# Will this change to a Trainium2 kernel pass its check?

The kernel runs 3 model parts in a row (pe, gru, lumina) on the 8 cores of one Trainium2 chip. It is written with Tile and Bass and kept as a source tree under src/, which a build step joins into one file. The check builds it, runs it in the instruction-level simulator with the race detector on, and compares the outputs with a reference. The source before the change passes.

## The change

~~~diff
--- a/src/common/exchange.py
+++ b/src/common/exchange.py
@@ -13,4 +13,11 @@
         body()
         n = cc.remote_dma_broadcast_einops(recv, send, remote_sem=cc.sems[0], repeat=pattern)
         return cc.wait_inc(cc.sems[0], n, acquire=[recv], block_collective=hold)
+def publish(tc, sends, wholes, stream="outputs", body=nothing):
+    with tc.collective(replica_groups=ALL, shared_outs=wholes, sems=1, stream=stream) as cc:
+        body()
+        n = 0
+        for recv, send, pattern, sizes in sends:
+            n += cc.remote_dma_broadcast_einops(recv, send, remote_sem=cc.sems[0], repeat=pattern, sizes=sizes)
+        cc.wait_inc(cc.sems[0], n, acquire=wholes)
 
--- a/src/common/first.py
+++ b/src/common/first.py
@@ -1,16 +1,15 @@
 from concourse import mybir
 from concourse.libnrt import get_dma_mask_from_physical, logical_to_physical_core_id
 from concourse.replica_groups import CoreAddress
-from src.common.exchange import ALL, nothing
+from src.common.exchange import ALL
 CORES, NODE = 8, 128
 def route(core):
     rank = core % CORES
     there = logical_to_physical_core_id(core - rank, 0)
     return rank, CoreAddress.from_physical(there), get_dma_mask_from_physical(logical_to_physical_core_id(core, 0), there)
-def to_first(tc, sends, wholes, stream, body=nothing):
+def to_first(tc, sends, wholes, stream):
     total = len(sends) * sum(bin(route(core)[2]).count("1") for core in range(CORES))
     with tc.collective(replica_groups=ALL, shared_outs=wholes, sems=1, stream=stream) as cc:
-        body()
         for arm in tc.SwitchCoreId([mybir.EngineType.Pool], n=NODE):
             rank, first, mask = route(arm.logical)
             for place, source in sends:
--- a/src/gru/drive.py
+++ b/src/gru/drive.py
@@ -6,7 +6,8 @@
 def selectors(nc, t, k, s):
     s.se.up(nc.vector.memset(t["gsel"][:, :, :], 0.0))
     s.se.wait(nc.vector, 1)
-    s.se.up(nc.vector.tensor_copy(t["gsel"][:, :, 0:16], k.ident[0:96, 0:96].rearrange("p (t i) -> p t i", t=c.STEPS)))
+    nc.vector.memset(t["gsel"][96:97, :, :], 1.0)
+    s.se.up(nc.vector.tensor_copy(t["gsel"][0:96, :, 0:16], k.ident[0:96, 0:96].rearrange("p (t i) -> p t i", t=c.STEPS)))
 def transpose_rows(nc, a, t, k, s, half):
     for q in range(4) if half == 0 else range(4, 6):
         last = nc.tensor.transpose(a.bank_bf(5, 96, at=96 * q), t["y_g"][:, 128 * q : 128 * q + 128], k.ident[0:96, 0:96])
@@ -18,30 +19,30 @@
     pe = nc.tensor
     if b == 0:
         s.xt.wait(pe, 1)
-        for ticket in tk["gb"] + tk["w_in"]:
+        for ticket in tk["w_in"]:
             stream.need(pe, ticket)
     if b in (3, 4):
         s.hm.wait(pe, 1)
         s.hl.wait(pe, 2)
     at = BLOCK * b
-    bias = t["gb_rz"][:, at : at + BLOCK] if b < 4 else t["gb_n"][:, at - 1536 : at - 1536 + BLOCK]
     out = a.bank(BANKS[b], BLOCK, rows=slice(0, 96))
-    pe.matmul(out, lhsT=t["ones"][0:1, 0:96], rhs=bias, start=True, stop=False)
     for q in range(c.K):
-        last = pe.matmul(out, lhsT=t["gxT"][:, q, :], rhs=t["w_in"][:, q, at : at + BLOCK], start=False, stop=q == c.K - 1)
+        last = pe.matmul(out, lhsT=t["gxT"][:, q, :], rhs=t["w_in"][:, q, at : at + BLOCK], start=q == 0, stop=q == c.K - 1)
     s.pb.up(last)
 def driven(t, at, w):
     return t["gdrz"][:, at : at + w] if at < 1536 else t["gdn"][:, at - 1536 : at - 1536 + w]
 def store_all(nc, a, t, s, b):
-    src, out = a.bank(BANKS[b], BLOCK, rows=slice(0, 96)), driven(t, BLOCK * b, BLOCK)
+    src, out = a.bank(BANKS[b], BLOCK, rows=slice(0, 96)), driven(t, BLOCK * b, BLOCK)[0:96]
     if b % 2:
         s.pb.wait(nc.scalar, b + 1)
         s.da.up(nc.scalar.copy(out, src))
     else:
         s.pb.wait(nc.vector, b + 1)
         s.dv.up(nc.vector.tensor_copy(out, src))
-def share(nc, a, t, s, step, gate):
+def share(nc, a, t, s, stream, tk, step, gate):
     pe = nc.tensor
+    for ticket in tk["gb"]:
+        stream.need(pe, ticket)
     (s.r, s.z, s.t2)[gate].wait(pe, step)
     s.dv.wait(pe, gate + 1)
     s.da.wait(pe, gate + 1)
--- a/src/gru/load.py
+++ b/src/gru/load.py
@@ -15,9 +15,7 @@
     return k
 def small(nc, t, ins, stream):
     sp = nc.sync
-    k = {"gb": [stream.load(sp, t["gb_rz"][:, :], ins["gru_b_in"][0:1536].partition_broadcast(1)),
-                stream.load(sp, t["gb_n"][:, :], ins["gru_b_in"][1536:2304].partition_broadcast(1))]}
-    k["gh0"] = [stream.load(sp, t["gh0"][32 * g : 32 * g + 16, :], ins["gru_h0"][:, c.W * g : c.W * g + c.W]) for g in range(c.FOLD)]
+    k = {"gh0": [stream.load(sp, t["gh0"][32 * g : 32 * g + 16, :], ins["gru_h0"][:, c.W * g : c.W * g + c.W]) for g in range(c.FOLD)]}
     k["gb_o"] = [stream.load(sp, t["gb_o"][:, :], ins["gru_b_o"][:].partition_broadcast(64))]
     k["gb_ol"] = []
     for g in range(4):
@@ -26,4 +24,7 @@
     return k
 def last_rows(nc, t, stream):
     return [stream.load(nc.sync, t["gxl"][32 * g : 32 * g + 32, :], t["y_g"][64:96, c.OUT_W * (g % 2) : c.OUT_W * (g % 2) + c.OUT_W]) for g in range(4)]
+def bias(nc, t, ins, stream):
+    return {"gb": [stream.load(nc.sync, t["gdrz"][96:97, :], ins["gru_b_in"][0:1536].partition_broadcast(1)),
+                   stream.load(nc.sync, t["gdn"][96:97, :], ins["gru_b_in"][1536:2304].partition_broadcast(1))]}
 
--- a/src/gru/plan.py
+++ b/src/gru/plan.py
@@ -3,14 +3,12 @@
     "w_in": ("B", 0, (128, 6, 2304), BF),
     "w_back": ("B", 27648, (128, 6, 2304), BF),
     "gw_o": ("B", 55296, (128, 6, 768), BF),
-    "gb_rz": ("D", 15872, (1, 1536), BF),
-    "gb_n": ("D", 25600, (1, 768), BF),
     "gtr": ("D", 27136, (128, 6, 64), BF),
     "gb_ol": ("D", 27904, (128, 384), BF),
     "gxT": ("D", 38656, (128, 6, 96), BF),
-    "gsel": ("D", 39808, (96, 6, 32), BF),
-    "gdrz": ("D", 55296, (96, 1536), BF),
-    "gdn": ("D", 19456, (96, 768), BF),
+    "gsel": ("D", 39808, (97, 6, 32), BF),
+    "gdrz": ("D", 55296, (97, 1536), BF),
+    "gdn": ("D", 19456, (97, 768), BF),
     "gh": ("D", 40960, (128, 192), F32),
     "gh0": ("D", 41728, (128, 192), BF),
     "gzh": ("D", 42112, (128, 192), BF),
--- a/src/gru/section.py
+++ b/src/gru/section.py
@@ -12,6 +12,7 @@
     done = {}
     a.used.clear()
     with tc.tile_critical(name="gru", done=done):
+        tk |= load.bias(nc, t, ins, stream)
         tk["gxl"] = load.last_rows(nc, t, stream)
         e = iter(range(mlp.M))
         down_e(nc, a, t, s, e, 8)
@@ -23,19 +24,19 @@
             drive.all_rows(nc, a, t, s, stream, tk, b)
         down_e(nc, a, t, s, e, 6)
         for gate in (0, 2, 1):
-            drive.share(nc, a, t, s, 0, gate)
+            drive.share(nc, a, t, s, stream, tk, 0, gate)
         for step in range(c.STEPS):
             for gate in (0, 2, 1):
                 recur.state_share(nc, a, t, s, stream, tk, step, gate)
             if step + 1 < c.STEPS:
-                drive.share(nc, a, t, s, step + 1, 0)
+                drive.share(nc, a, t, s, stream, tk, step + 1, 0)
                 warm(nc, a, t, 1)
-                drive.share(nc, a, t, s, step + 1, 2)
+                drive.share(nc, a, t, s, stream, tk, step + 1, 2)
             else:
                 out.early(nc, a, t, s, stream, tk)
             recur.turn_state(nc, a, t, k, s, step, "zh")
             if step + 1 < c.STEPS:
-                drive.share(nc, a, t, s, step + 1, 1)
+                drive.share(nc, a, t, s, stream, tk, step + 1, 1)
                 down_e(nc, a, t, s, e, 7)
                 warm(nc, a, t, 1 if step > 1 else 0)
             recur.turn_state(nc, a, t, k, s, step, "on")
--- a/src/lumina/out.py
+++ b/src/lumina/out.py
@@ -1,11 +1,8 @@
+from src.common import exchange
 from src.lumina import config as c
-def sends(t):
-    out = []
-    for g in range(4):
-        for n in range(2):
-            place = lambda rank, n=n, g=g: t["lout"][16 * rank : 16 * rank + 16, n, c.W * g : c.W * g + c.W]
-            out.append((place, t["ly"][32 * g + 16 * n : 32 * g + 16 * n + 16, :]))
-    return out
+def send(tc, t, body):
+    sends = [(t["lout"][:, :, c.W * g : c.W * g + c.W], t["ly"][32 * g : 32 * g + 32, :], "R (n i) f -> S (R i) n f", {"n": 2}) for g in range(4)]
+    exchange.publish(tc, sends, [t["lout"][:, :, :]], None, body)
 def store(nc, t, out, here):
     rows = out.rearrange("(n p) d -> p n d", n=2)
     nc.sync.dma_start(out=rows[:, 0, :], in_=t["lout"][:, 0, :], cond=here[0])
--- a/src/schedule.py
+++ b/src/schedule.py
@@ -58,6 +58,6 @@
         order.behind(tc, store, arrived, "output stores run beside lumina's MLP, not beside its exchanges")
     sections.feed_forward(tc, a, t, k, stream, tk)
     exchange.scatter(tc, [(t["lpr"][:, u, :], t[f"lps{u}"][:, :]) for u in range(2)], "R (S i) f -> S (R i) f")
-    to_first(tc, l_out.sends(t), [t["lout"][:, :, :]], "y2", lambda: sections.finish(tc, a, t, k))
+    l_out.send(tc, t, lambda: sections.finish(tc, a, t, k))
     l_out.store(nc, t, outs[2], (pid == 0, pid_act == 0))
 
~~~

## Review

The change moves the GRU input bias into row 96 of gdrz and gdn, deletes gb_rz and gb_n, and replaces the last to_first with a broadcast publish. Which sections does src/schedule.py run, and in what order?

~~~text
$ cat -n src/schedule.py | sed -n '1,62p'
1	from src.common import exchange, order
2	from src.common.arena import Arena
3	from src.common.consts import Consts
4	from src.common.first import to_first
5	from src.common.sems import Sems
6	from src.common.stream import Stream
7	from src.gru import out as gru_out
8	from src.gru import section as gru_section
9	from src.gru.plan import PLAN as GRU_PLAN
10	from src.lumina import attention_true_max as l_true_max
11	from src.lumina import mod, sections
12	from src.lumina import out as l_out
13	from src.lumina.plan import EARLY as LUMINA_EARLY
14	from src.lumina.plan import PLAN as LUMINA_PLAN
15	from src.pe import attention_true_max, back, front, load, mlp_section
16	from src.pe import out as pe_out
17	from src.pe.plan import PLAN as PE_PLAN
18	def run(tc, ins, outs):
19	    nc = tc.nc
20	    Sems.start()
21	    a = Arena(nc)
22	    k = Consts(tc, a)
23	    t = a.place(PE_PLAN)
24	    a.place(LUMINA_EARLY)
25	    a.place(GRU_PLAN)
26	    a.place(LUMINA_PLAN)
27	    nc.vector.memset(t["ones"][:, :], 1.0)
28	    nc.vector.memset(t["V"][:, :, 64:128], 1.0)
29	    k.early(nc)
30	    k.sums(nc)
31	    stream = Stream(tc)
32	    def before_mix():
33	        tk = front.section(tc, a, t, k, ins, stream)
34	        tc.no_sync_barrier()
35	        load.own_rows(nc, t, ins, nc.gpsimd.partition_id())
36	        attention_true_max.again(tc, a, t, k)
37	        return tk
38	    tk = exchange.scatter(tc, [(t["recv_g"][:, :, :], t["send_g"][:, :, :]), (t["recv_e"][:, :, :], t["send_e"][:, :, :])], body=before_mix)
39	    back.section(tc, a, t, k, ins, stream, tk)
40	    every = mod.gather(tc, t)
41	    mlp_section.section(tc, a, t, k, ins, stream, tk, every)
42	    tc.no_sync_barrier()
43	    pid, pid_act = nc.sync.partition_id(), nc.scalar.partition_id()
44	    y0, y1 = pe_out.buffers(nc), gru_out.buffer(nc)
45	    to_first(tc, pe_out.sends_g(t, y0[0]), [y0[0][:, :]], "y0")
46	    exchange.gather(tc, t["hn_all"][:, :, :, :], t["hn_own"][:, :, :], "R p q i -> S p R q i", hold=True,
47	                    body=lambda: gru_section.section(tc, a, t, k, ins, stream, tk, every))
48	    tc.no_sync_barrier()
49	    to_first(tc, pe_out.sends_e(t, y0[1]) + gru_out.sends(t, y1), [y0[1][:, :], y1[:, :]], "y1")
50	    flag = l_true_max.load_flag(nc, t)
51	    def before_heads():
52	        sections.attend(tc, a, t, k, stream, tk)
53	        l_true_max.again(tc, a, t, k, flag)
54	    exchange.scatter(tc, [(t["lrecv"][:, :, :, :], t["lsend"][:, :, :, :])], "R p n S i -> S p n R i", before_heads)
55	    sections.project(tc, a, t, k, stream, tk)
56	    arrived = exchange.gather(tc, t["lh2_all"][:, :, :, :], t["lh2_own"][:, :, :], "R p q i -> S p R q i")
57	    for store in (*pe_out.store(nc, y0, outs[0], pid == 0), nc.sync.dma_start(out=outs[1][:, :], in_=y1[:, :], cond=pid == 0)):
58	        order.behind(tc, store, arrived, "output stores run beside lumina's MLP, not beside its exchanges")
59	    sections.feed_forward(tc, a, t, k, stream, tk)
60	    exchange.scatter(tc, [(t["lpr"][:, u, :], t[f"lps{u}"][:, :]) for u in range(2)], "R (S i) f -> S (R i) f")
61	    to_first(tc, l_out.sends(t), [t["lout"][:, :, :]], "y2", lambda: sections.finish(tc, a, t, k))
62	    l_out.store(nc, t, outs[2], (pid == 0, pid_act == 0))
~~~

Which rows of gsel, gdrz and gdn do selectors, store_all and share in src/gru/drive.py write and read, and which waits guard them?

~~~text
$ cat -n src/gru/drive.py | sed -n '1,59p'
1	from src.gru import config as c
2	R, Z, N = 0, 1, 2
3	BLOCK, BANKS = 384, (0, 1, 2, 3, 4, 7)
4	def rows(g):
5	    return slice(32 * g, 32 * g + 32)
6	def selectors(nc, t, k, s):
7	    s.se.up(nc.vector.memset(t["gsel"][:, :, :], 0.0))
8	    s.se.wait(nc.vector, 1)
9	    s.se.up(nc.vector.tensor_copy(t["gsel"][:, :, 0:16], k.ident[0:96, 0:96].rearrange("p (t i) -> p t i", t=c.STEPS)))
10	def transpose_rows(nc, a, t, k, s, half):
11	    for q in range(4) if half == 0 else range(4, 6):
12	        last = nc.tensor.transpose(a.bank_bf(5, 96, at=96 * q), t["y_g"][:, 128 * q : 128 * q + 128], k.ident[0:96, 0:96])
13	    s.yt.up(last)
14	def store_rows(nc, a, t, s):
15	    s.yt.wait(nc.vector, 2)
16	    s.xt.up(nc.vector.tensor_copy(t["gxT"][:, :, :].rearrange("p q i -> p (q i)"), a.bank_bf(5, 576)))
17	def all_rows(nc, a, t, s, stream, tk, b):
18	    pe = nc.tensor
19	    if b == 0:
20	        s.xt.wait(pe, 1)
21	        for ticket in tk["gb"] + tk["w_in"]:
22	            stream.need(pe, ticket)
23	    if b in (3, 4):
24	        s.hm.wait(pe, 1)
25	        s.hl.wait(pe, 2)
26	    at = BLOCK * b
27	    bias = t["gb_rz"][:, at : at + BLOCK] if b < 4 else t["gb_n"][:, at - 1536 : at - 1536 + BLOCK]
28	    out = a.bank(BANKS[b], BLOCK, rows=slice(0, 96))
29	    pe.matmul(out, lhsT=t["ones"][0:1, 0:96], rhs=bias, start=True, stop=False)
30	    for q in range(c.K):
31	        last = pe.matmul(out, lhsT=t["gxT"][:, q, :], rhs=t["w_in"][:, q, at : at + BLOCK], start=False, stop=q == c.K - 1)
32	    s.pb.up(last)
33	def driven(t, at, w):
34	    return t["gdrz"][:, at : at + w] if at < 1536 else t["gdn"][:, at - 1536 : at - 1536 + w]
35	def store_all(nc, a, t, s, b):
36	    src, out = a.bank(BANKS[b], BLOCK, rows=slice(0, 96)), driven(t, BLOCK * b, BLOCK)
37	    if b % 2:
38	        s.pb.wait(nc.scalar, b + 1)
39	        s.da.up(nc.scalar.copy(out, src))
40	    else:
41	        s.pb.wait(nc.vector, b + 1)
42	        s.dv.up(nc.vector.tensor_copy(out, src))
43	def share(nc, a, t, s, step, gate):
44	    pe = nc.tensor
45	    (s.r, s.z, s.t2)[gate].wait(pe, step)
46	    s.dv.wait(pe, gate + 1)
47	    s.da.wait(pe, gate + 1)
48	    for g in range(c.FOLD):
49	        pe.matmul(a.bank(gate, c.W, rows(g)), lhsT=t["gsel"][:, step, :], rhs=driven(t, c.D * gate + c.W * g, c.W), start=True, stop=gate == 2, skip_group_check=True)
50	def first_state(nc, a, t, k, s, stream, tk):
51	    for ticket in tk["gh0"]:
52	        stream.need(nc.tensor, ticket)
53	    s.h.wait(nc.tensor, 1)
54	    s.pt.up(turn(nc, a, t["gh0"], k, True, True))
55	def turn(nc, a, part, k, start, stop):
56	    nc.tensor.matmul(a.bank(3, 128), lhsT=part[:, 0:128], rhs=k.ident, start=start, stop=stop, skip_group_check=True)
57	    for half in range(2):
58	        last = nc.tensor.matmul(a.bank(4, 128, rows=slice(64 * half, 64 * half + 64)), lhsT=part[:, 128:192], rhs=k.ident, start=start, stop=stop, skip_group_check=True)
59	    return last
~~~

The lines showed share waiting on dv and da, store_all writing all rows of a block of 384 columns, and selectors zeroing all of gsel and copying into 16 of its 32 columns, while the new row 96 fills all 32. Hazards so far: row 96 of gsel, gdrz and gdn sharing bytes with other tiles, the order of the bias DMA into gdrz and gdn, padding columns, and the broadcast. Which offsets and rows does the GRU plan give?

~~~text
$ cat -n src/gru/plan.py | sed -n '1,29p'
1	from src.common.arena import BF, F32
2	PLAN = {
3	    "w_in": ("B", 0, (128, 6, 2304), BF),
4	    "w_back": ("B", 27648, (128, 6, 2304), BF),
5	    "gw_o": ("B", 55296, (128, 6, 768), BF),
6	    "gb_rz": ("D", 15872, (1, 1536), BF),
7	    "gb_n": ("D", 25600, (1, 768), BF),
8	    "gtr": ("D", 27136, (128, 6, 64), BF),
9	    "gb_ol": ("D", 27904, (128, 384), BF),
10	    "gxT": ("D", 38656, (128, 6, 96), BF),
11	    "gsel": ("D", 39808, (96, 6, 32), BF),
12	    "gdrz": ("D", 55296, (96, 1536), BF),
13	    "gdn": ("D", 19456, (96, 768), BF),
14	    "gh": ("D", 40960, (128, 192), F32),
15	    "gh0": ("D", 41728, (128, 192), BF),
16	    "gzh": ("D", 42112, (128, 192), BF),
17	    "gon": ("D", 42496, (128, 192), BF),
18	    "ghT": ("D", 43008, (128, 6, 6, 32), BF),
19	    "gr": ("D", 45312, (128, 192), F32),
20	    "gz": ("D", 46080, (128, 192), F32),
21	    "gt": ("D", 49152, (128, 192), F32),
22	    "gn": ("D", 49920, (128, 192), F32),
23	    "glast": ("D", 50688, (128, 6, 32), BF),
24	    "gb_o": ("D", 51200, (64, 768), BF),
25	    "gom": ("D", 54272, (128, 192), F32),
26	    "gyp": ("D", 61440, (64, 768), BF),
27	    "gxl": ("D", 62976, (128, 384), BF),
28	    "gyl": ("D", 14336, (128, 384), BF),
29	}
~~~

For the overlap hazard of row 96 the pe plan matters, since its tiles come earlier in the run. Which pe tiles lie in region D over the bytes of gsel, gdrz and gdn?

~~~text
$ cat -n src/pe/plan.py | sed -n '1,65p'
1	from src.common.arena import BF, F32, I32
2	PLAN = {
3	    "x": ("A", 0, (128, 10, 1024), BF),
4	    "hT": ("A", 20480, (128, 8, 1280), BF),
5	    "wraw": ("A", 40960, (128, 3, 8, 128), BF),
6	    "wqkv": ("A", 47104, (128, 3, 8, 128), BF),
7	    "hrow0": ("A", 53248, (128, 1024), BF),
8	    "hrow1": ("A", 55296, (128, 1024), BF),
9	    "hrow2": ("D", 30720, (128, 1024), BF),
10	    "qk0": ("A", 57344, (128, 2, 1280), BF),
11	    "csrow": ("A", 62464, (128, 2, 10, 32), BF),
12	    "w_down": ("A", 0, (128, 32, 1024), BF),
13	    "w_up0": ("B", 0, (128, 8, 2048), BF),
14	    "w_up1": ("B", 32768, (128, 8, 2048), BF),
15	    "w_o": ("C", 0, (128, 8, 1024), BF),
16	    "csdup": ("D", 19456, (128, 2, 10, 128), BF),
17	    "vec": ("D", 3136, (128, 48), F32),
18	    "gain": ("D", 3328, (128, 8), F32),
19	    "bqk": ("D", 3872, (128, 2), BF),
20	    "gb_a": ("D", 3424, (128, 2, 8), BF),
21	    "mv": ("D", 3456, (128, 16, 2), F32),
22	    "rs": ("D", 3584, (128, 16), F32),
23	    "beff": ("D", 3648, (128, 4), F32),
24	    "raw": ("D", 3680, (128, 2, 12), F32),
25	    "ksm": ("D", 3776, (128, 8), F32),
26	    "fm": ("D", 3808, (128, 8), F32),
27	    "flag": ("D", 3840, (1, 1), I32),
28	    "fmx": ("D", 2912, (128, 2, 3), F32),
29	    "cosT": ("D", 4096, (128, 1280), BF),
30	    "sinT": ("D", 6656, (128, 1280), BF),
31	    "QA": ("D", 9216, (128, 1280), BF),
32	    "QB": ("D", 11776, (128, 1280), BF),
33	    "KA": ("D", 28160, (128, 1280), BF),
34	    "KB": ("D", 61440, (128, 1280), BF),
35	    "V": ("D", 14336, (128, 10, 192), BF),
36	    "bvrow": ("D", 18176, (1, 128), BF),
37	    "bvraw": ("D", 18432, (1, 128), BF),
38	    "sq0": ("D", 25600, (128, 512), BF),
39	    "sq1": ("D", 26624, (128, 512), BF),
40	    "rope_tmp": ("D", 32768, (128, 2, 512), BF),
41	    "PT": ("D", 19456, (128, 3, 1024), BF),
42	    "nmx": ("D", 27648, (128, 10, 2), BF),
43	    "rc": ("D", 30720, (128, 2, 256), F32),
44	    "cl": ("D", 32768, (128, 2, 256), F32),
45	    "send_g": ("D", 34816, (128, 8, 96), BF),
46	    "send_e": ("D", 36352, (128, 8, 64), BF),
47	    "recv_g": ("D", 37376, (128, 8, 96), BF),
48	    "recv_e": ("D", 38912, (128, 8, 64), BF),
49	    "xo_g": ("D", 39936, (96, 1024), BF),
50	    "xo_e": ("D", 41984, (128, 512), BF),
51	    "bc_g": ("D", 43008, (128, 4, 1024), BF),
52	    "bc_e": ("D", 51200, (128, 4, 512), BF),
53	    "xb_g": ("D", 55296, (96, 1024), F32),
54	    "xb_e": ("D", 59392, (128, 512), F32),
55	    "h2T": ("D", 61440, (128, 8, 160), BF),
56	    "ones": ("D", 64000, (128, 128), BF),
57	    "vrow": ("D", 64256, (48, 128), BF),
58	    "hid": ("D", 4096, (128, 32, 160), BF),
59	    "bb_g": ("D", 19456, (96, 1024), F32),
60	    "bb_e": ("D", 23552, (128, 512), F32),
61	    "h2_g": ("D", 25600, (96, 1024), BF),
62	    "h2_e": ("D", 27648, (128, 512), BF),
63	    "y_g": ("D", 28672, (96, 1024), BF),
64	    "y_e": ("D", 30720, (128, 512), BF),
65	}
~~~

The plans put gsel on recv_e's last block in row 96, gdrz over xb_g and gdn over bb_g, whose 96 rows stop short of row 96, and gdn also over csdup and PT, which have 128 rows. Where the small loads and the selectors are called decides what runs before them. Does src/pe/mlp_section.py call them, and in which critical section?

~~~text
$ cat -n src/pe/mlp_section.py | sed -n '1,52p'
1	from src.common.sems import Sems, close
2	from src.gru import drive
3	from src.gru import load as gru_load
4	from src.lumina import bound, fold, mod, tables
5	from src.lumina import load as l_load
6	from src.pe import ln_m, mlp
7	def section(tc, a, t, k, ins, stream, tk, every):
8	    nc = tc.nc
9	    s = Sems(tc, "pm", own="ge y fin", pe="mt gt bt lt lp up dn", act="ld", dve="mc bs lf lw lc fy se gm bb xm lq ls lb lf2")
10	    done = {}
11	    a.used.clear()
12	    with tc.tile_critical(name="pe_mlp", done=done):
13	        s.gm.wait(nc.sync, 1)
14	        s.bb.wait(nc.sync, 2)
15	        tk |= gru_load.small(nc, t, ins, stream)
16	        row = stream.load(nc.sync, t["modrow"][:, :], every.rearrange("r o (c p) -> (r o c) p", p=128))
17	        s.up.wait(nc.sync, mlp.M // 2)
18	        tk |= gru_load.w_in(nc, t, ins, stream)
19	        s.up.wait(nc.sync, mlp.M)
20	        tk |= gru_load.weights(nc, t, ins, stream)
21	        s.lw.wait(nc.sync, 1)
22	        s.bt.wait(nc.sync, 1)
23	        tk |= l_load.mlp_down(nc, t, ins, stream)
24	        for m in range(mlp.M):
25	            mlp.up(nc, a, t, s, stream, tk, m)
26	            if m == 24:
27	                tables.transpose(nc, a, t, k, s)
28	        s.ge.wait(nc.tensor, mlp.M - 3)
29	        fold.head_vectors(nc, a, t, k, s, stream, tk)
30	        bound.spread(nc, a, t, s)
31	        mod.columns(nc, a, t, k, s, stream, row)
32	        s.lc.wait(nc.tensor, 1)
33	        mlp.down_g(nc, a, t, s, stream, tk, 0)
34	        fold.biases(nc, a, t, s, stream, tk)
35	        mlp.down_g(nc, a, t, s, stream, tk, 1)
36	        for m in range(mlp.M):
37	            mlp.gelu(nc, a, t, s, m)
38	            if m == 14:
39	                tables.duplicate(nc, t, s, stream, tk)
40	        s.gm.up(nc.vector.memset(t["gh0"][:, :], 0.0))
41	        ln_m.prepare(nc, t, s)
42	        ln_m.residual(nc, t, s)
43	        bound.squares(nc, t, s, stream, tk)
44	        tables.store(nc, a, t, s)
45	        mod.store_columns(nc, a, t, s)
46	        fold.projections(nc, t, s, stream, tk)
47	        drive.selectors(nc, t, k, s)
48	        mlp.finish(nc, a, t, s, "g", 0)
49	        fold.store(nc, a, t, s)
50	        bound.store(nc, a, t, s)
51	        mlp.finish(nc, a, t, s, "g", 1)
52	        close(nc, a, s, done, "dve act pe", [(s.ge, ["hid", 2]), (s.y, ["y_g"])], [every])
~~~

The row 96 memset in the changed selectors carries no increment of its own. What do up, wait and close in src/common/sems.py do, and does close drain the engines?

~~~text
$ cat -n src/common/sems.py | sed -n '1,45p'
1	ENGINES = {"pe": "tensor", "act": "scalar", "dve": "vector", "pool": "gpsimd"}
2	class Sem:
3	    def __init__(self, tc, name):
4	        self.sem = tc.alloc_semaphore(name)
5	        self.n = self.base = 0
6	        self.seen = {}
7	    def rebase(self):
8	        self.base = self.n
9	        return self
10	    def count(self):
11	        return self.n - self.base
12	    def up(self, inst, by=1):
13	        inst.then_inc(self.sem, by)
14	        self.n += by
15	        return self.count()
16	    def wait(self, engine, value):
17	        key = str(engine.engine)
18	        value += self.base
19	        if value > self.base and value > self.seen.get(key, 0):
20	            engine.wait_ge(self.sem, value)
21	            self.seen[key] = value
22	class Sems:
23	    banks = {}
24	    @classmethod
25	    def start(cls):
26	        cls.banks.clear()
27	    def __init__(self, tc, section, own="", **by_engine):
28	        for name in own.split():
29	            setattr(self, name, Sem(tc, f"{section}_{name}"))
30	        for engine, names in by_engine.items():
31	            bank = self.banks.setdefault(engine, [])
32	            for i, name in enumerate(names.split()):
33	                if i == len(bank):
34	                    bank.append(Sem(tc, f"{engine}_{i}"))
35	                assert not hasattr(self, name), name
36	                setattr(self, name, bank[i].rebase())
37	def close(nc, a, s, done, engines, early=(), dram=(), most=None, late=()):
38	    named = [n for _, names in early for n in names]
39	    for sem, names in early:
40	        done[(sem.sem, sem.n)] = a.whole(*names)
41	    if most:
42	        done[(most.sem, most.n)] = a.touched(*named, *late)
43	    for e in engines.split():
44	        s.fin.up(getattr(nc, ENGINES[e]).drain(fusable=True))
45	    done[(s.fin.sem, s.fin.n)] = (a.whole(*late) if most else a.touched(*named)) + list(dram)
~~~

For the padding hazard, the GRU recurrence decides. Do recur.py's products keep rows 16 to 31 of each fold apart from rows 0 to 15?

~~~text
$ cat -n src/gru/recur.py | sed -n '1,79p'
1	from concourse import mybir
2	from src.gru import config as c
3	from src.gru.drive import N, R, Z, rows, turn
4	AF = mybir.ActivationFunctionType
5	ALU = mybir.AluOpType
6	def state_share(nc, a, t, s, stream, tk, step, gate):
7	    pe = nc.tensor
8	    if step == 0 and gate == 0:
9	        for ticket in tk["w_back"]:
10	            stream.need(pe, ticket)
11	    if gate == 0:
12	        s.hm.wait(pe, step + 1)
13	        s.hl.wait(pe, 2 * step + 2)
14	    at = c.D * gate
15	    for q in range(c.K):
16	        for g in range(c.FOLD):
17	            out = a.bank(gate, c.W, rows(g), at=c.W if gate == 2 else 0)
18	            last = pe.matmul(out, lhsT=t["ghT"][:, step, q, :], rhs=t["w_back"][:, q, at + c.W * g : at + c.W * g + c.W],
19	                             start=gate == 2 and q == 0, stop=q == c.K - 1, skip_group_check=True)
20	    (s.pr, s.pz, s.pn)[gate].up(last)
21	def gates(nc, a, t, s, step):
22	    s.pr.wait(nc.scalar, step + 1)
23	    s.t1.wait(nc.scalar, step)
24	    s.r.up(nc.scalar.activation(t["gr"][:, :], a.bank(R, c.W), AF.Sigmoid))
25	    s.pz.wait(nc.scalar, step + 1)
26	    s.om.wait(nc.scalar, step)
27	    s.z.up(nc.scalar.activation(t["gz"][:, :], a.bank(Z, c.W), AF.Sigmoid))
28	    s.t2.wait(nc.scalar, step + 1)
29	    s.on.wait(nc.scalar, step)
30	    s.n.up(nc.scalar.activation(t["gn"][:, :], t["gt"][:, :], AF.Tanh))
31	def products(nc, a, t, s, step):
32	    v = nc.vector
33	    s.r.wait(v, step + 1)
34	    s.pn.wait(v, step + 1)
35	    s.n.wait(v, step)
36	    s.t1.up(v.tensor_tensor(out=t["gt"][:, :], in0=a.bank(N, c.W, at=c.W), in1=t["gr"][:, :], op=ALU.mult))
37	    s.t1.wait(v, step + 1)
38	    s.t2.up(v.tensor_tensor(out=t["gt"][:, :], in0=a.bank(N, c.W), in1=t["gt"][:, :], op=ALU.add))
39	    s.z.wait(v, step + 1)
40	    s.h.wait(v, step + 1)
41	    s.pt.wait(v, step + 1)
42	    s.zh.up(v.tensor_tensor(out=t["gzh"][:, :], in0=t["gz"][:, :], in1=t["gh"][:, :], op=ALU.mult))
43	    s.om.up(v.tensor_scalar(t["gom"][:, :], t["gz"][:, :], -1.0, 1.0, ALU.mult, ALU.add))
44	    s.n.wait(v, step + 1)
45	    s.om.wait(v, step + 1)
46	    s.on.up(v.tensor_tensor(out=t["gon"][:, :], in0=t["gom"][:, :], in1=t["gn"][:, :], op=ALU.mult))
47	def turn_state(nc, a, t, k, s, step, which):
48	    if which == "zh":
49	        s.zh.wait(nc.tensor, step + 1)
50	        turn(nc, a, t["gzh"], k, True, False)
51	    else:
52	        s.on.wait(nc.tensor, step + 1)
53	        s.pt.up(turn(nc, a, t["gon"], k, False, True))
54	def cut(x):
55	    return x.rearrange("p (g i) -> p g i", g=c.FOLD)
56	def store_main(nc, a, t, s, n):
57	    s.pt.wait(nc.vector, n + 1)
58	    if n < c.STEPS:
59	        s.hm.up(nc.vector.tensor_copy(t["ghT"][:, n, 0:4, :], cut(a.bank(3, 128))))
60	        if n:
61	            s.on.wait(nc.vector, n)
62	            s.h.up(nc.vector.tensor_tensor(out=t["gh"][:, :], in0=t["gzh"][:, :], in1=t["gon"][:, :], op=ALU.add))
63	    else:
64	        s.hm.up(nc.vector.tensor_copy(t["glast"][:, 0:4, 16:32], cut(a.bank(3, 128))[:, :, 0:16]))
65	def store_rest(nc, a, t, s, n):
66	    s.pt.wait(nc.scalar, n + 1)
67	    for half in range(2):
68	        p = slice(64 * half, 64 * half + 64)
69	        src = cut(a.bank(4, 128, rows=p))[:, half::2, :]
70	        if n < c.STEPS:
71	            s.hl.up(nc.scalar.copy(t["ghT"][p, n, 4:6, :], src))
72	        else:
73	            s.hl.up(nc.scalar.copy(t["glast"][p, 4:6, 16:32], src[:, :, 0:16]))
74	def keep(nc, t, s, n):
75	    s.hm.wait(nc.gpsimd, n + 1)
76	    s.hl.wait(nc.gpsimd, 2 * n + 2)
77	    src = t["ghT"][:, n, :, 0:16]
78	    out = t["gtr"][:, :, 16 * n - 16 : 16 * n] if n < 5 else t["glast"][:, :, 0:16]
79	    s.kp.up(nc.gpsimd.tensor_copy(out, src))
~~~

The padding rows stay apart: keep copies columns 0 to 15 and store_main and store_rest take 0 to 15 for glast, so the bias in rows 16 to 31 reaches no output. For the broadcast hazard the library decides the pattern and the sizes argument. Where are remote_dma_broadcast_einops, wait_inc and collective defined in the library?

~~~text
$ grep -rnE 'def (remote_dma_broadcast_einops|wait_inc|collective|remote_dma\w*|tile_critical)\b' lib/concourse
(library or docs, not printed)
~~~

The grep pointed to lib/concourse/tile.py lines 727, 952 and 2266, with line 952 the start of remote_dma_broadcast_einops. Does it take sizes, and what count does it return?

~~~text
$ cat -n lib/concourse/tile.py | sed -n '945,1024p'
(library or docs, not printed)
~~~

The wrapper at lines 952 to 1009 accepts sizes and returns the increment of the send's semaphore, so the four counts can be summed. The same grep named line 2266 of lib/concourse/tile.py for collective. What do stream and shared_outs do on entry, and what orders a remote write into lout after the local accesses?

~~~text
$ cat -n lib/concourse/tile.py | sed -n '2266,2345p'
(library or docs, not printed)
~~~

The allocation of the collective, which starts at line 2324, goes on past line 2345. What do the barrier, the shared_outs tokens and the semaphore slots demand for the default stream?

~~~text
$ cat -n lib/concourse/tile.py | sed -n '2345,2424p'
(library or docs, not printed)
~~~

A comment in lib/concourse/tile.py bounds the wait of a ready signal: arrivals announced so far on its own slots and on those of the collective before it under the same key, less any which that earlier one settled. publish awaits its four sends together, by one summed count. Still open are, among others, leftover names and recv_e under gsel row 96. Where does src/ use gb_rz, gb_n, gsel, recv_e, xb_g, bb_g, PT and lout?

~~~text
$ grep -rnE 'gb_rz|gb_n\b|gsel|recv_e|xb_g|bb_g"|"PT"|lout|"lln"|tk\["gb"\]|\.se\.wait|gdrz|gdn' src
src/pe/proj.py:31:                last = nc.tensor.matmul(a.bank(2, rows=slice(64 * n, 64 * n + 64)), lhsT=t["recv_e"][:, ch, :], rhs=t["w_o"][:, ch, 512 * n : 512 * n + 512], start=ch == 0, stop=ch == 7)
src/pe/attention_true_max.py:34:        p = t["PT"][:, n % 3, :]
src/pe/plan.py:41:    "PT": ("D", 19456, (128, 3, 1024), BF),
src/pe/plan.py:48:    "recv_e": ("D", 38912, (128, 8, 64), BF),
src/pe/plan.py:53:    "xb_g": ("D", 55296, (96, 1024), F32),
src/pe/plan.py:59:    "bb_g": ("D", 19456, (96, 1024), F32),
src/pe/ln_a.py:7:    stream.need(nc.vector, tk["gb"][0])
src/pe/ln_a.py:11:    for ticket in [tk["gb"][1]] + tk["w"] + [tk["bv"]]:
src/pe/attention.py:42:    s.ex.up(nc.scalar.activation(t["PT"][:, n % 3, :], a.bank(pair_of(n)[0], 1024), AF.Exp, bias=t["ksm"][:, 7:8], scale=c.SCALE))
src/pe/attention.py:54:            last = nc.tensor.matmul(a.bank(2 + b % 2, Q, at=Q * h), lhsT=t["V"][:, j, 64 * h : 64 * h + 128], rhs=t["PT"][:, n % 3, 512 * h + Q * kt : 512 * h + Q * kt + Q],
src/pe/load.py:30:    for ticket in tk["w"] + tk["cs"] + tk["gb"] + tk["bqk"] + [tk["bv"]]:
src/gru/drive.py:7:    s.se.up(nc.vector.memset(t["gsel"][:, :, :], 0.0))
src/gru/drive.py:8:    s.se.wait(nc.vector, 1)
src/gru/drive.py:9:    s.se.up(nc.vector.tensor_copy(t["gsel"][:, :, 0:16], k.ident[0:96, 0:96].rearrange("p (t i) -> p t i", t=c.STEPS)))
src/gru/drive.py:21:        for ticket in tk["gb"] + tk["w_in"]:
src/gru/drive.py:27:    bias = t["gb_rz"][:, at : at + BLOCK] if b < 4 else t["gb_n"][:, at - 1536 : at - 1536 + BLOCK]
src/gru/drive.py:34:    return t["gdrz"][:, at : at + w] if at < 1536 else t["gdn"][:, at - 1536 : at - 1536 + w]
src/gru/drive.py:49:        pe.matmul(a.bank(gate, c.W, rows(g)), lhsT=t["gsel"][:, step, :], rhs=driven(t, c.D * gate + c.W * g, c.W), start=True, stop=gate == 2, skip_group_check=True)
src/gru/plan.py:6:    "gb_rz": ("D", 15872, (1, 1536), BF),
src/gru/plan.py:7:    "gb_n": ("D", 25600, (1, 768), BF),
src/gru/plan.py:11:    "gsel": ("D", 39808, (96, 6, 32), BF),
src/gru/plan.py:12:    "gdrz": ("D", 55296, (96, 1536), BF),
src/gru/plan.py:13:    "gdn": ("D", 19456, (96, 768), BF),
src/gru/load.py:18:    k = {"gb": [stream.load(sp, t["gb_rz"][:, :], ins["gru_b_in"][0:1536].partition_broadcast(1)),
src/gru/load.py:19:                stream.load(sp, t["gb_n"][:, :], ins["gru_b_in"][1536:2304].partition_broadcast(1))]}
src/schedule.py:38:    tk = exchange.scatter(tc, [(t["recv_g"][:, :, :], t["send_g"][:, :, :]), (t["recv_e"][:, :, :], t["send_e"][:, :, :])], body=before_mix)
src/schedule.py:61:    to_first(tc, l_out.sends(t), [t["lout"][:, :, :]], "y2", lambda: sections.finish(tc, a, t, k))
src/lumina/plan.py:54:    "lln": ("B", 59392, (128, 768), F32),
src/lumina/plan.py:70:    "lout": ("B", 55296, (128, 2, 1536), BF),
src/lumina/qkv.py:45:    tmp = t["lln"][:, 256 * js[0] : 256 * (js[-1] + 1)]
src/lumina/out.py:6:            place = lambda rank, n=n, g=g: t["lout"][16 * rank : 16 * rank + 16, n, c.W * g : c.W * g + c.W]
src/lumina/out.py:11:    nc.sync.dma_start(out=rows[:, 0, :], in_=t["lout"][:, 0, :], cond=here[0])
src/lumina/out.py:12:    nc.scalar.dma_start(out=rows[:, 1, :], in_=t["lout"][:, 1, :], cond=here[1])
~~~

No gb_rz or gb_n stays after the patch, gb of the pe loads is read in ln_a and load alone, and recv_e is read by the PE in proj.py line 31. Whether the library accepts the exact pattern of publish stays open. Bytes, tickets, padding rows and semaphore counts come out safe on the lines read. Does the check of the changed kernel agree?

## Verdict

1. The change moves the GRU input bias into row 96 of gdrz and gdn, adds a ones row to gsel, and turns the last send to the first core into a broadcast on the default stream.
2. Bytes: xb_g and bb_g share gdrz's and gdn's bytes but have 96 rows. PT is older; its PE reads precede the s.up waits of sync in pe_mlp. gsel row 96 lies on recv_e, whose reader (proj.py line 31) takes all partitions, so the old memset met the same reader.
3. Bias loads: all_rows waited for gb before; now share does, before its first matmul. store_all writes rows 0 to 95. load.bias replaces the pe ticket gb before share reads it.
4. The row 96 memset follows the wait for se 1 and has no increment; close drains DVE before fin.
5. The bias now reaches padding rows 16 to 31. gh0 keeps them finite, rows do not mix, and keep takes columns 0 to 15, as store_main and store_rest do for glast.
6. Broadcast: in each of the four sends, row 16n+i of sender R's 32-row slice of ly lands at lout row 16R+i, block n, as before. The ready signal covers lout and waits for the lpr arrivals, which lpr's scatter sent earlier. One slot takes the summed count.
7. Open: whether the lower library accepts the split (n i); the source of that check was not read. It weighs most, yet scatter already splits partitions, so acceptance is likely.

Forecast: passes.

## The check

~~~text
tile_stack_pe_gru_lumina.py: 49 modules, 2161 lines
Relative error of output 0 in the simulator: 3.133e-03
Relative error of output 1 in the simulator: 4.561e-03
Relative error of output 2 in the simulator: 5.010e-03
1 passed
~~~

## What the pass rests on

The check passed with relative errors of 3.133e-03, 4.561e-03 and 5.010e-03, so the open pattern was accepted. The wait of the PE on the gb tickets in share orders the bias loads before the reads of row 96. Does the check report a race or a bad read once that wait is gone?

In share of src/gru/drive.py the PE waits for the two gb tickets, the loads of the bias into row 96 of gdrz and gdn, issued on the sync queue at the start of the gru section. The waits on dv and da there cover rows 0 to 95. The tickets that the PE needs earlier, gh0 and w_in, belong to loads issued before the bias. Without this wait nothing read orders the DMA writes of row 96 before the share matmuls, so the race detector should report a RaceCondition.

~~~diff
--- a/src/gru/drive.py
+++ b/src/gru/drive.py
@@ -41,8 +41,6 @@
         s.dv.up(nc.vector.tensor_copy(out, src))
 def share(nc, a, t, s, stream, tk, step, gate):
     pe = nc.tensor
-    for ticket in tk["gb"]:
-        stream.need(pe, ticket)
     (s.r, s.z, s.t2)[gate].wait(pe, step)
     s.dv.wait(pe, gate + 1)
     s.da.wait(pe, gate + 1)
~~~

The build should succeed, then the simulator should stop at a read of gdrz in share.

~~~text
tile_stack_pe_gru_lumina.py: 49 modules, 2159 lines
E   concourse.bass_interp.WorkerFailure: Worker process crashed during simulation: 1 (exit code 1), 2 (exit code 1), 3 (exit code 1), 4 (exit code 1), 5 (exit code 1), 6 (exit code 1), 7 (exit code 1), 8 (exit code 1)
E   Worker 1 raised RuntimeError: Attempt to read data for sbuf tensor timed_kernel/gdrz_200 (id: 106) accessed memory that's partially uninitialized [len(self.mem_ids) = 164]
E   caused by RuntimeError: in instruction I-2996: OpDebugInfo(OpDebugInfoData { op_name: None, tensorizer_id: None, filename: Some("tile_stack_pe_gru_lumina.py"), lineno: Some(498), bass_funcname: Some("gru_drive__share"), kernel_name: Some("test_tile_stack_pe_gru_lumina:timed_kernel"), 
E   (The other workers' errors are in this exception's `raised`, and on stderr.)
1 failed
~~~

## Why

After the change the PE reads the GRU bias in share of src/gru/drive.py, from row 96 of gdrz and gdn, which two loads on the sync queue fill; share first makes the PE wait for both gb tickets. With that wait the check passed; without it the run stopped at a read of gdrz in share, partially uninitialized, which bears it out for gdrz. No run isolates gdn, gsel's ones row, the padding rows or the broadcast.

The verdict was right; the try's forecast slipped at naming a RaceCondition. The message comes from the check that a read finds bytes last written through the tensor it reads.

In the two versions that passed, the PE waited for the gb tickets ahead of its first read of the bias, in all_rows before, in share after; dropping it from share failed.

Read before the verdict: src/schedule.py:1-62, src/gru/drive.py:1-59, src/gru/plan.py:1-29, src/pe/plan.py:1-65, src/pe/mlp_section.py:1-52, src/common/sems.py:1-45, src/gru/recur.py:1-79, lib/concourse/tile.py:945-1024, lib/concourse/tile.py:2266-2345, lib/concourse/tile.py:2345-2424.
